# Will this change to a Trainium2 kernel pass its check?

The kernel runs 3 model parts in a row (internlm, longf, tinymoe) on the 8 cores of one Trainium2 chip. It is written with Tile and Bass and kept as a source tree under src/, which a build step joins into one file. The check builds it, runs it in the instruction-level simulator with the race detector on, and compares the outputs with a reference. The source before the change passes.

## The change

~~~diff
--- a/src/internlm/gather.py
+++ b/src/internlm/gather.py
@@ -1,4 +1,4 @@
-from src.common.exchange import send
+from src.common.exchange import send, signal
 from src.common.routes import IDS, order, rank, to_any
 from src.internlm.config import FIRST, GROUP, OWN, tile_of
 def pool(k, i):
@@ -13,6 +13,18 @@
                     send(g, to_any(arm, peer), to[:, 0:FIRST], t.mine[:, 0, lo : lo + FIRST], s.x1r0, s.x1s)
                 elif i == tile_of(peer):
                     send(g, to_any(arm, peer), to[:, FIRST:OWN], t.mine[:, i, 128 * h : 128 * h + 128], s.x1r1, s.x1s)
+def tell(k, name):
+    g, s = k.nc.gpsimd, k.s
+    for arm in g.switch_core_id(n=IDS):
+        signal(g, arm, 0, getattr(s, f"{name}{rank(arm)}"), s.sts)
+def hear_sp(k, names):
+    sp, s = k.nc.sync, k.s
+    for arm in sp.switch_core_id(n=IDS):
+        if rank(arm) == 0:
+            for name in names:
+                for r in range(8):
+                    sp.wait_ge(getattr(s, f"{name}{r}"), 1)
+                    sp.drain()
 def sent_pool(k):
     k.nc.gpsimd.wait_ge(k.s.x1s, 8 * GROUP * (8 + 2 * 4))
 
--- a/src/internlm/plan.py
+++ b/src/internlm/plan.py
@@ -15,8 +15,8 @@
     "wo": (B, (128, 16, 1024), BF), "mixT": (B + 32768, (128, 8, 2, 160), BF),
 }
 LOCAL = "idl con sq tx xe acc rp ra ve kt ke sc mx ex rc nm pt te pv me oo ys nt nv zy".split()
-REMOTE = ["x1r0", "x1r1", "y0c", "y0r"]
-SENT = ["x1s", "y0cs", "y0s"]
+REMOTE = ["x1r0", "x1r1", "y0c", "y0r"] + [f"{n}{r}" for n in ("pa", "pb", "pc") for r in range(8)]
+SENT = ["x1s", "y0cs", "y0s", "sts"]
 def load(k):
     nc, t, ins = k.nc, k.t, k.ins
     x = [(t.x[:, i], ins["internlm_x"][128 * i : 128 * i + 128, :]) for i in range(TILES)]
--- a/src/schedule.py
+++ b/src/schedule.py
@@ -176,6 +176,8 @@
     handover.sent_pool(k)
     handover.halo_pool(k)
     deliver.pool(k)
+    k.nc.gpsimd.wait_ge(k.s.me, 16)
+    gather.tell(k, "pa")
     scatter.pool(k)
 def longf_sp(k):
     lplan.load_up(k)
@@ -218,7 +220,9 @@
     scatter.pool(k)
 def mlp_sp(k):
     lplan.load_down(k)
+    gather.hear_sp(k, ("pa", "pb"))
     mplan.load_pieces(k, 2, 5)
+    gather.hear_sp(k, ("pc",))
 def mlp_pe(k):
     gates.pe(k)
     output.begin_pe(k, 1)
@@ -270,10 +274,15 @@
     enter.scale_dve(k)
     enter.gain_dve(k)
 def mlp_pool(k):
+    k.nc.gpsimd.wait_ge(k.s.xv, 1)
+    gather.tell(k, "pb")
     mlp.share_pool(k)
+    k.nc.gpsimd.wait_ge(k.s.dc, 1)
+    gather.tell(k, "pc")
     parts.pool(k, 0)
     parts.pool(k, 1)
     enter.pool(k)
+    k.nc.gpsimd.wait_ge(k.s.sts, 3)
 def experts_sp(k):
     mplan.load_pieces(k, 5, 15)
 def experts_pe(k):
~~~

## Review

Nothing has been printed yet beyond the change itself, which adds remote signals pa, pb, pc and a counter sts. Which files does src/ hold, and where are plan and schedule, which the change edits, and exchange, from which it imports signal?

~~~text
$ wc -l src/*
    1 src/NAME
  206 src/build.py
   32 src/common/arena.py
   38 src/common/consts.py
    7 src/common/exchange.py
   29 src/common/layernorm.py
   23 src/common/routes.py
   52 src/common/softmax.py
   17 src/common/stream.py
    6 src/common/types.py
    4 src/common/warm.py
   35 src/internlm/attend.py
   25 src/internlm/config.py
   47 src/internlm/deliver.py
   17 src/internlm/gather.py
   22 src/internlm/heads.py
  110 src/internlm/layer.py
   14 src/internlm/norm.py
   38 src/internlm/output.py
   43 src/internlm/plan.py
   47 src/internlm/project.py
   24 src/internlm/turn.py
   38 src/longf/attend.py
   15 src/longf/config.py
   40 src/longf/finish.py
   26 src/longf/handover.py
  156 src/longf/layer.py
   63 src/longf/mlp.py
   38 src/longf/output.py
   29 src/longf/parts.py
   46 src/longf/plan.py
   50 src/longf/project.py
   13 src/longf/scatter.py
   46 src/main.py
  309 src/schedule.py
   13 src/tinymoe/config.py
   20 src/tinymoe/down.py
   44 src/tinymoe/enter.py
   38 src/tinymoe/experts.py
   22 src/tinymoe/gates.py
   77 src/tinymoe/layer.py
   46 src/tinymoe/plan.py
   48 src/tinymoe/reduce.py
 2014 total
~~~

The listing shows src/common/exchange.py with 7 lines. The import of signal in the change depends on that file. What do its lines define, and which arguments does each function take and in which order?

~~~text
$ cat -n src/common/exchange.py | sed -n '1,7p'
1	from src.common.routes import for_signal
2	def send(g, to, out, in_, recv, sent):
3	    pid, rid, mask = to
4	    g.remote_dma(out, in_, recv, sent, pid, rid, mask)
5	def signal(g, arm, peer, recv, sent):
6	    pid, rid, mask = for_signal(arm, peer)
7	    g.remote_sem_update(recv, sent, pid, rid, mask)
~~~

exchange.py defines signal as a remote_sem_update. The change edits src/schedule.py around lines 176, 218 and 270. Which calls surround the added waits in the pool and sync functions around lines 176 and 218?

~~~text
$ cat -n src/schedule.py | sed -n '161,240p'
161	        lattend.turned_act(k, u)
162	def longf_dve(k):
163	    lproject.bias_dve(k)
164	    for n in range(2):
165	        lproject.dve(k, n)
166	    lattend.max_dve(k, 10)
167	    lattend.max_dve(k, 11)
168	    for u in UNITS:
169	        lattend.weigh_dve(k, u)
170	        if u + 2 in UNITS:
171	            lattend.max_dve(k, u + 2)
172	        if u > 10:
173	            lattend.mixed_dve(k, u - 1)
174	    lattend.mixed_dve(k, 15)
175	def longf_pool(k):
176	    handover.sent_pool(k)
177	    handover.halo_pool(k)
178	    deliver.pool(k)
179	    scatter.pool(k)
180	def longf_sp(k):
181	    lplan.load_up(k)
182	    mplan.load_pieces(k, 1, 2)
183	def longf_pe(k):
184	    warm.pe(k, 14, 6)
185	    for n in range(2):
186	        lproject.pe(k, n)
187	    for u in (10, 11, 12):
188	        lattend.scores_pe(k, u)
189	    lattend.turn_pe(k, 10)
190	    lattend.turn_pe(k, 11)
191	    lattend.mix_pe(k, 10)
192	    lattend.scores_pe(k, 13)
193	    lattend.turn_pe(k, 12)
194	    lattend.mix_pe(k, 11)
195	    lattend.scores_pe(k, 14)
196	    lattend.scores_pe(k, 15)
197	    lattend.mix_pe(k, 12)
198	    lattend.turn_pe(k, 13)
199	    for u in (14, 15):
200	        lattend.turn_pe(k, u)
201	        lattend.mix_pe(k, u - 1)
202	    lattend.mix_pe(k, 15)
203	def longf_act(k):
204	    for n in range(2):
205	        lproject.act(k, n)
206	    for step, u in zip("xxtxttxxtxtt", (10, 11, 10, 12, 11, 12, 13, 14, 13, 15, 14, 15)):
207	        (lattend.exp_act if step == "x" else lattend.turned_act)(k, u)
208	def longf_dve(k):
209	    lproject.bias_dve(k)
210	    for n in range(2):
211	        lproject.dve(k, n)
212	    steps = {"m": lattend.max_dve, "w": lattend.weigh_dve, "o": lattend.mixed_dve}
213	    for step, u in zip("mmwmwowommwomwowoo", (10, 11, 10, 12, 11, 10, 12, 11, 13, 14, 13, 12, 15, 14, 13, 15, 14, 15)):
214	        steps[step](k, u)
215	def longf_pool(k):
216	    handover.sent_pool(k)
217	    handover.halo_pool(k)
218	    scatter.pool(k)
219	def mlp_sp(k):
220	    lplan.load_down(k)
221	    mplan.load_pieces(k, 2, 5)
222	def mlp_pe(k):
223	    gates.pe(k)
224	    output.begin_pe(k, 1)
225	    for b in (3, 4, 5):
226	        output.block_pe(k, 1, b)
227	    loutput.pe(k)
228	    output.begin_pe(k, 2)
229	    output.block_pe(k, 2, 6)
230	    loutput.pair_pe(k)
231	    output.block_pe(k, 2, 7)
232	    warm.pe(k, 3, 6)
233	    mlp.turn_pe(k)
234	    warm.pe(k, 14, 6)
235	    for q in range(3):
236	        mlp.up_pe(k, q)
237	    for tile in range(2):
238	        for q in range(3):
239	            mlp.down_pe(k, tile, q)
240	    deliver.pe(k)
~~~

The last part of src/schedule.py, with mlp_pool and the experts functions, has not been printed. What do lines 241 to 309 hold?

~~~text
$ cat -n src/schedule.py | sed -n '241,309p'
241	    warm.pe(k, 16, 5)
242	    finish.pe(k)
243	    warm.pe(k, 8, 5)
244	    enter.pair_pe(k)
245	    warm.pe(k, 3, 5)
246	    enter.pick_pe(k)
247	    warm.pe(k, 14, 5)
248	def mlp_act(k):
249	    loutput.act(k)
250	    k.nc.scalar.preload_act_table_set("gelu_apprx_tanh_and_others")
251	    for q in range(3):
252	        mlp.gelu_act(k, q)
253	    k.nc.scalar.preload_act_table_set("natural_log_exp_and_others")
254	    parts.copy_act(k)
255	    deliver.act(k)
256	    finish.act(k)
257	    enter.squares_act(k)
258	    enter.rms_act(k)
259	def mlp_dve(k):
260	    gates.diagonal_dve(k)
261	    gates.dve(k)
262	    output.dve(k, 1)
263	    loutput.dve(k)
264	    mlp.turned_dve(k)
265	    output.dve(k, 2)
266	    loutput.rest_dve(k)
267	    parts.copy_dve(k)
268	    parts.add_dve(k)
269	    finish.dve(k)
270	    enter.scale_dve(k)
271	    enter.gain_dve(k)
272	def mlp_pool(k):
273	    mlp.share_pool(k)
274	    parts.pool(k, 0)
275	    parts.pool(k, 1)
276	    enter.pool(k)
277	def experts_sp(k):
278	    mplan.load_pieces(k, 5, 15)
279	def experts_pe(k):
280	    for e in range(5):
281	        experts.pe(k, "gate", e)
282	        experts.pe(k, "up", e)
283	        if e:
284	            down.pe(k, e - 1)
285	    down.pe(k, 4)
286	def experts_act(k):
287	    k.nc.scalar.preload_act_table_set("silu_and_others")
288	    for e in range(5):
289	        experts.silu_act(k, e)
290	    reduce.copy_act(k, 1)
291	def experts_dve(k):
292	    for e in range(5):
293	        experts.hidden_dve(k, e)
294	    reduce.copy_dve(k, 0)
295	    reduce.copy_dve(k, 2)
296	    reduce.add_dve(k)
297	def experts_pool(k):
298	    deliver.pool(k)
299	    finish.clear_pool(k)
300	    finish.pool(k)
301	    reduce.clear_pool(k)
302	    finish.arrived_pool(k)
303	    reduce.scatter_pool(k)
304	    reduce.finish_pool(k)
305	ATTENTION = (consts.act, attention_sp, attention_pool, attention_pe, attention_act, attention_dve)
306	LONGF = (longf_sp, longf_pool, longf_pe, longf_act, longf_dve)
307	ARRIVAL = (deliver.arrived_sp,)
308	MLP = (mlp_sp, mlp_pool, mlp_pe, mlp_act, mlp_dve)
309	EXPERTS = (experts_sp, experts_pool, experts_pe, experts_act, experts_dve)
~~~

Lines 175 and 215 of src/schedule.py both define longf_pool; the hunk at 176 touches the first, whose body has deliver.pool, and line 306 names longf_pool once. Hazards: pa never signalled (deadlock), sts short of 3, missing s.me, s.xv or s.dc. How does src/build.py join modules and treat two definitions?

~~~text
$ cat -n src/build.py | sed -n '1,80p'
1	"""Joins the modules under src/ into the graded kernel file: python src/build.py [output file].
2	
3	The modules import each other as usual, by full path: "from src.common.arena import place", "from src.common import arena".
4	The walk starts at src/main.py. In the joined file each module's top-level names get the module's path as a prefix, so two
5	modules may use the same name. Not supported: "import *", imports of src modules inside a function, look-ups of a
6	module's names by string (globals(), getattr on a module), assignments to another module's names.
7	"""
8	import ast
9	import json
10	import sys
11	from pathlib import Path
12	
13	SRC = Path(__file__).resolve().parent
14	NAME = (SRC / "NAME").read_text().strip()
15	FUNCS = (ast.FunctionDef, ast.AsyncFunctionDef, ast.Lambda)
16	COMPS = (ast.ListComp, ast.SetComp, ast.DictComp, ast.GeneratorExp)
17	
18	
19	def path_of(module):
20	    return SRC.parent / (module.replace(".", "/") + ".py")
21	
22	
23	def bound(nodes):
24	    """Names that these statements bind in their own scope."""
25	    out, todo = set(), list(nodes)
26	    while todo:
27	        n = todo.pop()
28	        if isinstance(n, (ast.FunctionDef, ast.AsyncFunctionDef, ast.ClassDef)):
29	            out.add(n.name)
30	        elif isinstance(n, (ast.Import, ast.ImportFrom)):
31	            out |= {(a.asname or a.name).split(".")[0] for a in n.names}
32	        elif isinstance(n, COMPS):
33	            todo += [x for x in ast.walk(n) if isinstance(x, ast.NamedExpr)]
34	        elif not isinstance(n, ast.Lambda):
35	            if isinstance(n, ast.Name) and not isinstance(n.ctx, ast.Load):
36	                out.add(n.id)
37	            if isinstance(n, (ast.ExceptHandler, ast.MatchAs, ast.MatchStar)) and n.name:
38	                out.add(n.name)
39	            todo += ast.iter_child_nodes(n)
40	    return out
41	
42	
43	class Module:
44	    def __init__(self, name):
45	        self.name, self.text = name, path_of(name).read_text()
46	        self.tree = ast.parse(self.text, str(path_of(name)))
47	        self.prefix = "" if name == "src.main" else name.removeprefix("src.").replace(".", "_") + "__"
48	        self.names, self.modules, self.drop, self.edits, self.strong, self.futures = {}, {}, [], [], set(), []
49	        for n in ast.walk(self.tree):
50	            ours = isinstance(n, ast.ImportFrom) and (n.level or (n.module or "").split(".")[0] == "src")
51	            ours = ours or isinstance(n, ast.Import) and any(a.name.split(".")[0] == "src" for a in n.names)
52	            if ours and (n not in self.tree.body or getattr(n, "level", 0)):
53	                sys.exit(f"{path_of(name)}:{n.lineno}: import src modules at the top of the file, by full path")
54	            if ours:
55	                self.drop.append(n)
56	                for a in n.names:
57	                    if isinstance(n, ast.Import):
58	                        if not a.asname:
59	                            sys.exit(f"{path_of(name)}:{n.lineno}: write 'import {a.name} as x'")
60	                        self.modules[a.asname] = a.name
61	                    elif path_of(f"{n.module}.{a.name}").exists():
62	                        self.modules[a.asname or a.name] = f"{n.module}.{a.name}"
63	                    else:
64	                        self.names[a.asname or a.name] = (n.module, a.name, n.lineno)
65	            elif isinstance(n, ast.ImportFrom) and n.module == "__future__":
66	                self.drop.append(n)
67	        self.own = bound(n for n in self.tree.body if n not in self.drop)
68	        self.imports = list(dict.fromkeys([m for m, _, _ in self.names.values()] + list(self.modules.values())))
69	
70	    def resolve(self, name, at):
71	        if name in self.own:
72	            return self.name, self.prefix + name
73	        if name not in self.names:
74	            sys.exit(f"{at}: {self.name} has no name {name}")
75	        module, there, line = self.names[name]
76	        return load(module).resolve(there, f"{path_of(self.name)}:{line}")
77	
78	    def edit(self, line, col, old, new):
79	        if new != old:
80	            self.edits.append((line, col, old, new))
~~~

The first part of src/build.py has been printed. What do lines 81 to 160 do with definitions that occur twice in one module?

~~~text
$ cat -n src/build.py | sed -n '81,160p'
81	
82	    def visit(self, n, scopes, top):
83	        """scopes: the local names of the enclosing functions; top: whether n runs when the module is loaded."""
84	        local = lambda name: any(name in s for s in scopes)
85	        at = f"{path_of(self.name)}:{getattr(n, 'lineno', 0)}"
86	        if isinstance(n, ast.Attribute) and isinstance(n.value, ast.Name) and n.value.id in self.modules and not local(n.value.id):
87	            assert isinstance(n.ctx, ast.Load) and n.lineno == n.end_lineno, f"{at}: not supported"
88	            home, new = load(self.modules[n.value.id]).resolve(n.attr, at)
89	            self.edits.append((n.lineno, n.col_offset, n.end_col_offset, new))
90	            top and self.strong.add(home)
91	            return
92	        if isinstance(n, ast.Name):
93	            if not local(n.id) and (n.id in self.own or n.id in self.names):
94	                home, new = self.resolve(n.id, at)
95	                self.edit(n.lineno, n.col_offset, n.id, new)
96	                top and self.strong.add(home)
97	            return
98	        if isinstance(n, (ast.Import, ast.ImportFrom)):
99	            if not scopes and self.prefix:
100	                for a in n.names:
101	                    short = (a.asname or a.name).split(".")[0]
102	                    if a.asname or "." not in a.name:
103	                        self.edits.append((a.lineno, a.col_offset, a.end_col_offset, f"{a.name} as {self.prefix}{short}"))
104	                    else:
105	                        self.edits.append((a.lineno, a.col_offset, a.end_col_offset, f"{a.name}, {short} as {self.prefix}{short}"))
106	            return
107	        if isinstance(n, ast.Global):
108	            self.edits.append((n.lineno, n.col_offset, n.end_col_offset, "global " + ", ".join(self.prefix + x for x in n.names)))
109	            return
110	        if isinstance(n, (ast.FunctionDef, ast.AsyncFunctionDef, ast.ClassDef)) and not local(n.name) and n.name in self.own:
111	            line = self.text.split("\n")[n.lineno - 1].encode()
112	            self.edit(n.lineno, line.index(n.name.encode(), line.index(b"class " if isinstance(n, ast.ClassDef) else b"def ", n.col_offset) + 4), n.name, self.prefix + n.name)
113	        if isinstance(n, FUNCS):
114	            a = n.args
115	            args = [*a.posonlyargs, *a.args, *a.kwonlyargs, *filter(None, (a.vararg, a.kwarg))]
116	            outer = [*a.defaults, *filter(None, a.kw_defaults), *getattr(n, "decorator_list", ())]
117	            outer += [x for x in (*(y.annotation for y in args), getattr(n, "returns", None)) if x]
118	            for x in outer:
119	                self.visit(x, scopes, top)
120	            body = n.body if isinstance(n.body, list) else [n.body]
121	            mine = bound(body) | {x.arg for x in args}
122	            mine -= {g for x in ast.walk(n) if isinstance(x, ast.Global) for g in x.names}
123	            inner = [s for s in scopes if not isinstance(s, frozenset)] + [mine]
124	            for x in body:
125	                self.visit(x, inner, False)
126	        elif isinstance(n, ast.ClassDef):
127	            for x in (*n.bases, *n.keywords, *n.decorator_list):
128	                self.visit(x, scopes, top)
129	            for x in n.body:
130	                self.visit(x, [*scopes, frozenset(bound(n.body))], top)
131	        elif isinstance(n, COMPS):
132	            self.visit(n.generators[0].iter, scopes, top)
133	            mine = {x.id for g in n.generators for x in ast.walk(g.target) if isinstance(x, ast.Name)}
134	            inner = [s for s in scopes if not isinstance(s, frozenset)] + [mine]
135	            for x in ast.iter_child_nodes(n):
136	                if x is n.generators[0]:
137	                    for y in (x.target, *x.ifs):
138	                        self.visit(y, inner, top)
139	                else:
140	                    self.visit(x, inner, top)
141	        else:
142	            for x in ast.iter_child_nodes(n):
143	                self.visit(x, scopes, top)
144	
145	    def joined(self):
146	        lines = [x.encode() for x in self.text.rstrip("\n").split("\n")]
147	        for line, col, old, new in sorted(set(self.edits), reverse=True):
148	            end = old if isinstance(old, int) else col + len(old.encode())
149	            lines[line - 1] = lines[line - 1][:col] + new.encode() + lines[line - 1][end:]
150	        for n in self.drop:
151	            lines[n.lineno - 1 : n.end_lineno] = [b""] * (n.end_lineno - n.lineno + 1)
152	        return [x.decode() for x in lines]
153	
154	
155	LOADED = {}
156	
157	
158	def load(name):
159	    if name not in LOADED:
160	        if not path_of(name).exists():
~~~

The tail of src/build.py, lines 161 to 206, has not been printed. Which rules there could drop, rename or refuse a function such as the first longf_pool?

~~~text
$ cat -n src/build.py | sed -n '161,206p'
161	            sys.exit(f"no such module: {name}")
162	        LOADED[name] = Module(name)
163	        for m in LOADED[name].imports:
164	            load(m)
165	    return LOADED[name]
166	
167	
168	def main():
169	    load("src.main")
170	    for m in LOADED.values():
171	        for n in m.tree.body:
172	            if n not in m.drop:
173	                m.visit(n, [], True)
174	
175	    def needs(a, b, seen):  # whether loading a needs b loaded first
176	        seen.add(a)
177	        return any(x == b or (x not in seen and needs(x, b, seen)) for x in LOADED[a].strong - {a})
178	
179	    order, begun = [], set()
180	
181	    def place(name):
182	        begun.add(name)
183	        m = LOADED[name]
184	        for x in (*m.imports, *sorted(m.strong)):
185	            if x not in begun and (x in m.strong or not any(needs(x, y, set()) for y in begun - set(order))):
186	                place(x)
187	        order.append(name)
188	
189	    for name in ["src.main", *LOADED]:
190	        if name not in begun:
191	            place(name)
192	    out, where = ['"""Built by src/build.py from the modules under src/: edit those."""', "from __future__ import annotations"], []
193	    for name in order:
194	        out.append(f"# ---- {name}")
195	        where.append((len(out), name.replace(".", "/") + ".py"))
196	        out += LOADED[name].joined()
197	    target = Path(sys.argv[1]) if len(sys.argv) > 1 else SRC.parent / f"tile_{NAME}.py"
198	    text = "\n".join(out) + "\n"
199	    compile(text, str(target), "exec")
200	    target.write_text(text)
201	    Path("lines_" + target.name + ".json").write_text(json.dumps(where))
202	    print(f"{target.name}: {len(order)} modules, {len(out)} lines")
203	
204	
205	if __name__ == "__main__":
206	    main()
~~~

src/main.py is named as the root of the join and has 46 lines. How does it allocate the semaphores of LOCAL, REMOTE and SENT, and in which order does it run the groups of engine functions?

~~~text
$ cat -n src/main.py | sed -n '1,46p'
1	from types import SimpleNamespace
2	from src import schedule
3	from src.common import arena, consts, stream
4	from src.internlm import plan as internlm
5	from src.longf import plan as longf
6	from src.tinymoe import plan as tinymoe
7	EIGHT = ("core_a", "core_b", "hbm")
8	FOUR = ("core_b", "hbm")
9	def input_shard_spec():
10	    return {
11	        **{f"internlm_{n}": (None, EIGHT) for n in ("w_q", "w_k", "w_v")},
12	        **{f"longf_{n}": (None, FOUR) for n in ("w_q", "w_k", "w_v", "w_up")}, "longf_w_down": (FOUR, None),
13	        **{f"longf_{n}": (FOUR,) for n in ("b_q", "b_k", "b_v", "b_up")},
14	        **{f"tinymoe_{n}": (EIGHT, None, None) for n in ("w_gate", "w_up", "w_down")}, "tinymoe_gates": (None, EIGHT),
15	    }
16	def section(k, name, begun, outputs, programs):
17	    k.t.used.clear()
18	    done = {}
19	    with k.tc.tile_critical(name=name, done=done):
20	        if begun:
21	            k.nc.sync.nop().then_inc(begun, 1)
22	        for program in programs:
23	            program(k)
24	        if begun:
25	            done[begun, 1] = [k.every, *(k.t.tensors[n] for n in sorted(k.t.used - set(outputs)))]
26	        done.update({(sem, 1): [k.t.tensors[n]] for n, sem in outputs.items()})
27	def tile_stack_internlm_longf_tinymoe_kernel(tc, ins, outs):
28	    nc = tc.nc
29	    k = SimpleNamespace(nc=nc, tc=tc, ins=ins, outs=outs)
30	    k.ring, k.big = stream.semaphores(tc)
31	    k.t = arena.place(nc, {**consts.PLACES, **internlm.PLACES, **longf.PLACES, **tinymoe.PLACES})
32	    k.bank, k.bank16, k.every = arena.banks(nc)
33	    sems = {n: tc.alloc_semaphore(n, fresh=True) for n in internlm.REMOTE + longf.REMOTE + tinymoe.REMOTE}
34	    sems |= {n: tc.alloc_semaphore(n) for n in internlm.LOCAL + longf.LOCAL + tinymoe.LOCAL + internlm.SENT + longf.SENT + tinymoe.SENT}
35	    sems |= {n: tc.alloc_semaphore(n) for n in ("go1", "go2", "go3", "go4", "y0d", "y1d", "y2d")}
36	    k.s = SimpleNamespace(**sems)
37	    section(k, "attention", k.s.go1, {}, schedule.ATTENTION)
38	    section(k, "longf", k.s.go2, {}, schedule.LONGF)
39	    section(k, "mlp", k.s.go3, {}, schedule.MLP)
40	    section(k, "experts", k.s.go4, {"y1": k.s.y1d, "y2": k.s.y2d}, schedule.EXPERTS)
41	    section(k, "arrival", None, {"y0": k.s.y0d}, schedule.ARRIVAL)
42	    first = nc.sync.dma_start(outs[0].rearrange("(i p) n -> p i n", p=128), k.t.y0)
43	    for h in range(2):
44	        nc.scalar.dma_start(outs[1].rearrange("(r t) (h n) -> h t r n", t=64, h=2)[h], k.t.y1[64 * h : 64 * h + 64])
45	    with tc.issue_after(first.ins):
46	        nc.sync.dma_start(outs[2][:], k.t.y2)
~~~

The waits that the change adds to src/schedule.py name s.me, s.xv, s.dc and s.sts. Where does src/ list, increment or wait for the semaphores me, xv and dc?

~~~text
$ grep -rnE '\b(LOCAL|REMOTE|SENT)\b|s\.(me|xv|dc|sts)\b|\b(xv|dc)\b|longf_pool' src
src/tinymoe/gates.py:17:    pe.wait_ge(s.me, FIRST_UNIT + UNITS)
src/tinymoe/down.py:11:            pe.wait_ge(s.dc, 1)
src/tinymoe/plan.py:15:LOCAL = "gp gq rq xs hp hw mg mu sl sb hd dw yy pd pa su zy2".split()
src/tinymoe/plan.py:16:REMOTE = ["x5r", "x6r", "x7r"]
src/tinymoe/plan.py:17:SENT = ["x5s", "x6s", "x7s"]
src/main.py:33:    sems = {n: tc.alloc_semaphore(n, fresh=True) for n in internlm.REMOTE + longf.REMOTE + tinymoe.REMOTE}
src/main.py:34:    sems |= {n: tc.alloc_semaphore(n) for n in internlm.LOCAL + longf.LOCAL + tinymoe.LOCAL + internlm.SENT + longf.SENT + tinymoe.SENT}
src/schedule.py:175:def longf_pool(k):
src/schedule.py:215:def longf_pool(k):
src/schedule.py:306:LONGF = (longf_sp, longf_pool, longf_pe, longf_act, longf_dve)
src/internlm/layer.py:27:        xv = xt[:].rearrange("t (p c) -> t c p", c=NC)
src/internlm/layer.py:31:                nc.tensor.transpose(pt[:, c], xv[:, 8 * b + c], k.ident[:])
src/internlm/plan.py:17:LOCAL = "idl con sq tx xe acc rp ra ve kt ke sc mx ex rc nm pt te pv me oo ys nt nv zy".split()
src/internlm/plan.py:18:REMOTE = ["x1r0", "x1r1", "y0c", "y0r"]
src/internlm/plan.py:19:SENT = ["x1s", "y0cs", "y0s"]
src/internlm/attend.py:32:    softmax.mix_pe(k, u, k.bank[7][:, 0:128], [k.t.v[:, j] for j in range(i + 1)], [(k.s.ve, i + 1), (k.s.me, u)])
src/internlm/gather.py:6:    g.wait_ge(s.me, GROUP * (i + 1))
src/common/softmax.py:52:    copy(dst, mix).then_inc(k.s.me, 1)
src/longf/parts.py:8:    k.nc.vector.tensor_copy(k.t.part2[:, 0], output_of(k, 0)).then_inc(k.s.dc, 1)
src/longf/parts.py:14:    g.wait_ge(s.dd if tile else s.dc, 1)
src/longf/mlp.py:16:    k.nc.vector.tensor_copy(k.t.x1T.rearrange("p c h t -> p (c h t)"), k.bank16[4][:, 0:HALF]).then_inc(k.s.xv, 1)
src/longf/mlp.py:19:    g.wait_ge(s.xv, 1)
src/longf/mlp.py:29:        pe.wait_ge(s.me, FIRST_UNIT + UNITS)
src/longf/plan.py:18:LOCAL = "bb lk lq ld la lo st pr rs ct xb xf xt xv up ge dn dc dd zz yb zy1".split()
src/longf/plan.py:19:REMOTE = ["x2r0", "x2r1", "x2o", "x2h", "x3r", "x4r", "x4b", "y1c", "y1r"]
src/longf/plan.py:20:SENT = ["x2s", "x2hs", "x3s", "x4s", "y1cs", "y1s"]
src/longf/attend.py:35:    softmax.mix_pe(k, u, mix_bank(k, u), [k.t.vv[:, j, 64 * h : 64 * h + 64] for j in range(n // 128)], [(k.s.me, max(u - 1, FIRST_UNIT))])
src/longf/scatter.py:6:    g.wait_ge(s.me, FIRST_UNIT + UNITS)
~~~

build.py keeps both definitions under one prefixed name, and its read lines drop only imports, so the later longf_pool at 215, without deliver.pool and without the pa call, likely prevails. s.me, s.xv and s.dc exist. How does src/internlm/deliver.py count sent signals?

~~~text
$ cat -n src/internlm/deliver.py | sed -n '1,47p'
1	from src.common.exchange import send, signal
2	from src.common.routes import CORES, EIGHT, IDS, order, rank, to_any
3	from src.internlm.config import BLOCKS, FIRST, GROUP, UNITS, columns_of, tile_of
4	def clear_dve(k):
5	    dve, s = k.nc.vector, k.s
6	    dve.wait_ge(s.pv, UNITS)
7	    dve.memset(k.t.y0, 0.0).then_inc(s.zy, 1)
8	def credit_pool(k):
9	    g, s = k.nc.gpsimd, k.s
10	    g.wait_ge(s.zy, 1)
11	    for arm in g.switch_core_id(n=IDS):
12	        for peer in order(0) if rank(arm) == 0 else ():
13	            signal(g, arm, peer, s.y0c, s.y0cs)
14	def pe(k):
15	    pe, t, s = k.nc.tensor, k.t, k.s
16	    pe.wait_ge(s.ys, 4)
17	    pe.wait_ge(s.ge, 2)
18	    for src, bank, n in ((t.yT, 2, 128), (t.yT0, 3, FIRST)):
19	        for b in range(BLOCKS):
20	            last = pe.transpose(k.bank16[bank][0:n, 128 * b : 128 * b + 128], src[:, b], t.ident)
21	        last.then_inc(s.nt, 1)
22	def act(k):
23	    a, t, s = k.nc.scalar, k.t, k.s
24	    a.wait_ge(s.x1s, 8 * GROUP * (8 + 2 * 4))
25	    for n, (dst, bank, rows) in enumerate(((t.yn, 2, 128), (t.yn0, 3, FIRST))):
26	        a.wait_ge(s.nt, n + 1)
27	        src = k.bank16[bank][0:rows]
28	        a.copy(dst[:, 0:384].rearrange("t (q b) -> t b q", b=3), src[:, 0:384].rearrange("t (b q) -> t b q", b=3))
29	        a.copy(dst[:, 384:1024], src[:, 384:1024]).then_inc(s.nv, 1)
30	def pool(k):
31	    g, t, s = k.nc.gpsimd, k.t, k.s
32	    g.wait_ge(s.nv, 2)
33	    g.wait_ge(s.y0c, 1)
34	    for arm in g.switch_core_id(n=IDS):
35	        i, first = tile_of(rank(arm)), FIRST * (tile_of(rank(arm)) - 1)
36	        for lo, at, n in columns_of(rank(arm)):
37	            send(g, to_any(arm, 0), t.y0[:, i, lo : lo + n], t.yn[:, at : at + n], s.y0r, s.y0s)
38	            send(g, to_any(arm, 0), t.y0[first : first + FIRST, 0, lo : lo + n], t.yn0[:, at : at + n], s.y0r, s.y0s)
39	def arrived_sp(k):
40	    sp, s = k.nc.sync, k.s
41	    sp.wait_ge(s.y0s, EIGHT * 4)
42	    for arm in sp.switch_core_id(n=IDS):
43	        if rank(arm) == 0:
44	            sp.wait_ge(s.y0cs, CORES)
45	            sp.wait_ge(s.y0r, EIGHT * CORES * 4)
46	    sp.clobber_nop([sp.lower_ap(k.t.y0)])
47	    sp.nop().then_inc(s.y0d, 1)
~~~

deliver.py lines 11 to 13 and 44 show eight signals against a wait of CORES, one count each, so pb and pc alone likely bring sts to 2, short of 3. tell and hear_sp are new functions; whether anything else in src/ raises a semaphore with a name built from pa, pb or pc is still to be shown. Which lines of src/ use getattr or the strings pa, pb and pc?

~~~text
$ grep -rnE 'getattr|\bp[abc][0-7]?\b|sem_inc|sem_clear|\.sts' src
src/tinymoe/down.py:14:            last = pe.matmul(y, t.hid3[:, e % 2, f], getattr(t, f"piece{j}")[:, f, 512 * b : 512 * b + 512], start=e == 0 and f == 0, stop=False, skip_group_check=True)
src/tinymoe/experts.py:17:    w, acc = getattr(t, f"piece{j}"), rows(k, kind, e)
src/tinymoe/reduce.py:18:    k.nc.scalar.copy(k.t.part[:, 512 * b : 512 * b + 512], k.bank[b][0:TOKENS]).then_inc(k.s.pa, 1)
src/tinymoe/reduce.py:21:    for sem, value, peers in ((s.pd, 1, range(0, 2)), (s.pa, 1, range(2, 5)), (s.pd, 2, range(5, 8))):
src/tinymoe/plan.py:15:LOCAL = "gp gq rq xs hp hw mg mu sl sb hd dw yy pd pa su zy2".split()
src/tinymoe/plan.py:38:        dst, src = getattr(k.t, f"piece{j}"), k.ins["tinymoe_w_" + kind][e]
src/internlm/project.py:17:            last = pe.matmul(acc[:, a:b], t.hT[:, i % 2, c], getattr(t, w)[:, c], start=c == 0 and n == 0, stop=c == CHUNKS - 1, skip_group_check=True)
src/common/arena.py:25:    def __getattr__(self, name):
src/common/routes.py:10:    there = PhysicalAddress.from_phys(int(arm) - arm.pa.phys + logical_to_physical_core_id(arm.logical - rank(arm) + peer))
src/common/routes.py:11:    return there.pnc, there.rid, get_fabric().get_dma_mask(arm.pa.rid, int(arm.pa.se_id), there.rid, int(there.se_id))
src/longf/handover.py:12:            send(g, to_near(arm, peer), t.lx[:, l, me % 2], t.yT[:, 0:3], getattr(s, f"x2r{l}"), s.x2s)
src/longf/project.py:19:    pe.wait_ge(getattr(s, f"x2r{l}"), SIXTEEN * OWNERS)
src/build.py:6:module's names by string (globals(), getattr on a module), assignments to another module's names.
src/build.py:52:            if ours and (n not in self.tree.body or getattr(n, "level", 0)):
src/build.py:85:        at = f"{path_of(self.name)}:{getattr(n, 'lineno', 0)}"
src/build.py:116:            outer = [*a.defaults, *filter(None, a.kw_defaults), *getattr(n, "decorator_list", ())]
src/build.py:117:            outer += [x for x in (*(y.annotation for y in args), getattr(n, "returns", None)) if x]
~~~

Only tinymoe/reduce.py line 18 raises s.pa, a different name from pa0 to pa7. Does the check on the changed kernel stop on the waits for pa and sts?

## Verdict

1. The change adds signals pa, pb, pc from each core to core 0, waits for them on core 0's sync engine in mlp_sp, and ends mlp_pool with a wait for sts at 3.
2. src/schedule.py defines longf_pool twice, at 175 and at 215. The hunk follows deliver.pool at 178, so tell for pa goes into the first. build.py gives both the same prefixed name and drops imports only; at run time the later definition is the one LONGF at 306 holds. It has no deliver.pool and no tell.
3. No other line raises pa0 to pa7: the one raise that the grep for pa shows is that of s.pa in tinymoe/reduce.py 18, another semaphore. Core 0's sync engine therefore likely stops at pa0 in mlp_sp, ahead of load_pieces(2, 5).
4. pb and pc are one remote_sem_update each. In deliver.py 11 to 13 and 44, eight signals meet CORES in y0cs, the sender's counter, so a signal likely counts 1 there; the sender's sts likely gains 1 from each of pb and pc, ending at 2. The pool wait for 3 likely hangs on every core.
5. Waits on xv and dc: mlp.py 16 and parts.py 8 raise them on the vector engine.
6. The missing pa weighs most: deadlock.

Forecast: deadlock.

## The check

~~~text
tile_stack_internlm_longf_tinymoe.py: 38 modules, 1525 lines
E   concourse.bass_interp.DeadlockException: Deadlock detected!
Core 1 deadlocked waiting for Sem228 (sts), sem=2 is_ge 3 in I-22243
Core 1 deadlocked waiting for Sem227 (y0s), sem=0 is_ge 32 in I-22439:  SP EventSemaphore wait:S[y0s]>=32 wait:S[go2]>=1  layer=timed_kernel
Core 1 deadlocked waiting for Sem243 (y1d), sem=0 is_ge 1 in I-22086: ACT DMACopy wait:S[y1d]>=1 out=[dt.bfloat16@out_1_set:[[768, 64], [49152, 8], [1, 384]]] in=[dt.bfloat16@timed_kernel/y1_165_set:[[3072, 64], [384, 8], [1, 384]]] queue=qActDynamicHW mode=Copy oob_is_err=True cce_op=AluOpType.bypass single_packet=False ant_dge_precooked=False  update:S[DMAHW0_88]+=16 layer=timed_kernel
Core 1 deadlocked waiting for Sem97 (barrier_Pool_Activation_PE_DVE_SP_release), sem=0 is_ge 1 in I-22375:  PE EventSemaphore wait:S[barrier_Pool_Activation_PE_DVE_SP_release]>=1  update:S[barrier_Pool_Activation_PE_DVE_SP_release]--1 layer=timed_kernel
Core 1 deadlocked waiting for Sem159 (x6r), sem=0 is_ge 64 in I-21909: DVE TensorTensor wait:S[x6r]>=64 out=[dt.float32@timed_kernel/s1_171_set:[[768, 96], [1, 768]]] in=[dt.float32@timed_kernel/got_172_set:[[1536, 96], [1, 768]], dt.float32@timed_kernel/got_172_set+768:[[1536, 96], [1, 768]]] op=AluOpType.add  update:S[su]++1 layer=timed_kernel
(cores stuck: [0, 1, 2, 3, 4, 5, 6, 7]; every core's waits and its program are in check.log)
1 failed
~~~

## Finding the cause

The run stalled as forecast: core 1's sts stands at 2 against a wait of 3, and the cores 0 to 7 are stuck. Core 0's own waits were not in the excerpt. Which of the semaphores sts, pa, pb and pc do the lines for core 0 and the other cores in check.log name?

~~~text
$ grep -rnE 'Core [0-7] deadlocked waiting for Sem[0-9]+ \((sts|pa[0-7]|pb[0-7]|pc[0-7])\)' check.log
17: Core 1 deadlocked waiting for Sem228 (sts), sem=2 is_ge 3 in instruction I-22243
7829: Core 7 deadlocked waiting for Sem228 (sts), sem=2 is_ge 3 in instruction I-22243
9038: Core 2 deadlocked waiting for Sem228 (sts), sem=2 is_ge 3 in instruction I-22243
18775: Core 0 deadlocked waiting for Sem125 (pa0), sem=0 is_ge 1 in instruction I-13562
18776: Core 0 deadlocked waiting for Sem228 (sts), sem=2 is_ge 3 in instruction I-22243
20797: Core 3 deadlocked waiting for Sem228 (sts), sem=2 is_ge 3 in instruction I-22243
20881: Core 5 deadlocked waiting for Sem228 (sts), sem=2 is_ge 3 in instruction I-22243
20965: Core 4 deadlocked waiting for Sem228 (sts), sem=2 is_ge 3 in instruction I-22243
21049: Core 6 deadlocked waiting for Sem228 (sts), sem=2 is_ge 3 in instruction I-22243
~~~

A move of the pa lines into the live longf_pool would put the wait for s.me ahead of scatter.pool. What does src/longf/scatter.py wait for, and can that wait already stand on the same count?

~~~text
$ cat -n src/longf/scatter.py | sed -n '1,13p'
1	from src.common.exchange import send
2	from src.common.routes import IDS, order, rank, to_near
3	from src.longf.config import FIRST_UNIT, HEADS, LOCAL_TOKEN, UNITS
4	def pool(k):
5	    g, t, s = k.nc.gpsimd, k.t, k.s
6	    g.wait_ge(s.me, FIRST_UNIT + UNITS)
7	    for arm in g.switch_core_id(n=IDS):
8	        me = rank(arm)
9	        for peer in order(me)[::2]:
10	            lo = LOCAL_TOKEN[peer]
11	            for h in range(HEADS):
12	                head = HEADS * (me % 4) + h
13	                send(g, to_near(arm, peer), t.mixo[64 * (head % 2) : 64 * (head % 2) + 64, head // 2], t.lmix[:, h, lo : lo + 64], s.x3r, s.x3s)
~~~

The wait for s.me compares with 16, while scatter.py uses FIRST_UNIT + UNITS. Which values does src/longf/config.py give to these two names?

~~~text
$ cat -n src/longf/config.py | sed -n '1,15p'
1	from src.internlm.config import LOADS as BEFORE
2	WIDTH, HEADS, HEAD = 768, 3, 64
3	CHUNKS = 6
4	HIDDEN = 6
5	MATES = 4
6	HALF = 384
7	OWNERS = 2
8	FIRST_UNIT = 10
9	UNITS = 6
10	SCALE = 0.125
11	LOCAL_TILE = ({1: 0, 2: 1}, {4: 0, 3: 1})
12	LOCAL_TOKEN = (0, 64, 128, 192, 128, 192, 0, 64)
13	LOAD_QKV, LOAD_BQK, LOAD_BV, LOAD_BO, LOAD_VEC, LOAD_BUP, LOAD_BDOWN = (BEFORE + n for n in (2, 6, 7, 8, 16, 17, 18))
14	LOADS = 19
15	BIG_O, BIG_UP, BIG_DOWN = 4, 6, 8
~~~

On core 0 the sync engine waits for pa and pb ahead of load_pieces(2, 5), so those loads must not be needed for pa or pb. Which ring and credits does src/tinymoe/plan.py give the pieces?

~~~text
$ cat -n src/tinymoe/plan.py | sed -n '1,46p'
1	from src.common import stream
2	from src.common.arena import R1, R2, R4, SLOTS
3	from src.common.routes import EIGHT
4	from src.common.types import BF, F32
5	from src.internlm.config import TILES
6	from src.tinymoe.config import BIG_PIECES, CHUNKS, LOAD_GATES, PIECES, SOURCES, WIDTH
7	PLACES = {
8	    "h": (R1 + 41600, (128, 3, 12, 32), BF), "y2": (R2 + 28288, (96, 1536), BF), "part": (R2 + 3712, (96, 1536), F32),
9	    "sg": (R2 + 19072, (128, 2, 4, 96), F32), "hid3": (R2 + 12928, (128, 2, 4, 96), BF), "s1": (R2 + 35200, (96, 4, 192), F32),
10	    "got": (R4, (96, 8, 192), F32), "gm": (R4 + 6400, (128, 12), BF), "gt": (R4 + 6432, (96, 5), BF),
11	    "gtf": (R4 + 6464, (96, 5), F32), "gb": (R4 + 6496, (128, 5, 96), F32), "xn": (R4 + 8416, (128, 384), BF), "hown": (R4 + 9184, (128, 12, 32), BF),
12	    "tb": (R4 + 9952, (96, 192), BF), "diag": (R2 + 3712, (96, 5, 96), BF),
13	    **{f"piece{j}": (SLOTS[j % len(SLOTS)], (128, 4, 1536) if kind == "down" else (128, 12, 512), BF) for j, (kind, _) in enumerate(PIECES)},
14	}
15	LOCAL = "gp gq rq xs hp hw mg mu sl sb hd dw yy pd pa su zy2".split()
16	REMOTE = ["x5r", "x6r", "x7r"]
17	SENT = ["x5s", "x6s", "x7s"]
18	EARLY = 5
19	def room(k, j):
20	    s = k.s
21	    if j == 0:
22	        return [(s.tx, 2 * TILES), (s.sq, 3 * TILES), (s.acc, TILES)]
23	    if j == 1:
24	        return [(s.lk, 2), (s.lq, 2)]
25	    if j < 4:
26	        return [(s.oo, 3), (s.up, 1)]
27	    if j == 4:
28	        return [(s.zz, 1)]
29	    entered = [(s.x5r, EIGHT * SOURCES)]
30	    if j < 9:
31	        return [(s.lo, 1), (s.up, 3), (s.dn, 2), *entered]
32	    return [(s.mg, 1), (s.mu, 1), (s.mg, 2), (s.mu, 2), (s.dw, 1), (s.mg, 3)][j - 9 : j - 8]
33	def load_small(k):
34	    stream.small(k.nc, k.ring, LOAD_GATES, [(k.t.gt, k.ins["tinymoe_gates"][:]), (k.t.gm, k.ins["tinymoe_g_m"].rearrange("(p c) -> p c", c=CHUNKS))])
35	def load_pieces(k, lo, hi):
36	    for j in range(lo, hi):
37	        kind, e = PIECES[j]
38	        dst, src = getattr(k.t, f"piece{j}"), k.ins["tinymoe_w_" + kind][e]
39	        if kind == "down":
40	            src = src.rearrange("(f p) n -> p f n", p=128)
41	            parts = [(dst[:, :, lo : lo + 512], src[:, :, lo : lo + 512]) for lo in range(0, WIDTH, 512)]
42	        else:
43	            src = src.rearrange("(p c) n -> p c n", c=CHUNKS)
44	            of = lambda ap, c: ap.rearrange("p (a b) n -> p b a n", b=3)[:, c] if j < EARLY else ap[:, 4 * c : 4 * c + 4]
45	            parts = [(of(dst, c), of(src, c)) for c in range(3)]
46	        stream.large(k.nc, k.big, BIG_PIECES[j], [(parts, room(k, j))])
~~~

The wait for s.dc in mlp_pool stands between share_pool and parts.pool. What does src/longf/parts.py require before dc rises, and does the pool engine feed it later?

~~~text
$ cat -n src/longf/parts.py | sed -n '1,29p'
1	from src.common.exchange import send
2	from src.common.routes import IDS, SIXTEEN, order, rank, to_near
3	from src.common.types import ALU
4	from src.longf.config import HALF, MATES
5	from src.longf.mlp import output_of
6	def copy_dve(k):
7	    k.nc.vector.wait_ge(k.s.dn, 1)
8	    k.nc.vector.tensor_copy(k.t.part2[:, 0], output_of(k, 0)).then_inc(k.s.dc, 1)
9	def copy_act(k):
10	    k.nc.scalar.wait_ge(k.s.dn, 2)
11	    k.nc.scalar.copy(k.t.part2[:, 1], output_of(k, 1)).then_inc(k.s.dd, 1)
12	def pool(k, tile):
13	    g, t, s = k.nc.gpsimd, k.t, k.s
14	    g.wait_ge(s.dd if tile else s.dc, 1)
15	    for arm in g.switch_core_id(n=IDS):
16	        me = rank(arm)
17	        for peer in order(me)[::2]:
18	            rows = slice(64 * (peer % 2), 64 * (peer % 2) + 64)
19	            for h in range(2 if peer % MATES // 2 == tile else 0):
20	                send(g, to_near(arm, peer), t.got2[64 * h : 64 * h + 64, me % MATES], t.part2[rows, tile, HALF * h : HALF * h + HALF], s.x4b, s.x4s)
21	def add_dve(k):
22	    dve, t, zz = k.nc.vector, k.t, k.s.zz
23	    dve.wait_ge(k.s.x4b, SIXTEEN * 2 * MATES)
24	    dve.tensor_tensor(t.sum2, t.got2[:, 0:2], t.got2[:, 2:4], ALU.add).then_inc(zz, 1)
25	    dve.wait_ge(k.s.xf, 1)
26	    dve.wait_ge(zz, 1)
27	    dve.tensor_tensor(t.x1, t.x1, t.sum2[:, 0], ALU.add).then_inc(zz, 1)
28	    dve.wait_ge(zz, 2)
29	    dve.tensor_tensor(t.x1, t.x1, t.sum2[:, 1], ALU.add).then_inc(zz, 1)
~~~

The two definitions of longf_pool decide where the edits go. How do the lines of the changed src/schedule.py from 174 to 226 read?

~~~text
$ cat -n src/schedule.py | sed -n '174,226p'
174	    lattend.mixed_dve(k, 15)
175	def longf_pool(k):
176	    handover.sent_pool(k)
177	    handover.halo_pool(k)
178	    deliver.pool(k)
179	    k.nc.gpsimd.wait_ge(k.s.me, 16)
180	    gather.tell(k, "pa")
181	    scatter.pool(k)
182	def longf_sp(k):
183	    lplan.load_up(k)
184	    mplan.load_pieces(k, 1, 2)
185	def longf_pe(k):
186	    warm.pe(k, 14, 6)
187	    for n in range(2):
188	        lproject.pe(k, n)
189	    for u in (10, 11, 12):
190	        lattend.scores_pe(k, u)
191	    lattend.turn_pe(k, 10)
192	    lattend.turn_pe(k, 11)
193	    lattend.mix_pe(k, 10)
194	    lattend.scores_pe(k, 13)
195	    lattend.turn_pe(k, 12)
196	    lattend.mix_pe(k, 11)
197	    lattend.scores_pe(k, 14)
198	    lattend.scores_pe(k, 15)
199	    lattend.mix_pe(k, 12)
200	    lattend.turn_pe(k, 13)
201	    for u in (14, 15):
202	        lattend.turn_pe(k, u)
203	        lattend.mix_pe(k, u - 1)
204	    lattend.mix_pe(k, 15)
205	def longf_act(k):
206	    for n in range(2):
207	        lproject.act(k, n)
208	    for step, u in zip("xxtxttxxtxtt", (10, 11, 10, 12, 11, 12, 13, 14, 13, 15, 14, 15)):
209	        (lattend.exp_act if step == "x" else lattend.turned_act)(k, u)
210	def longf_dve(k):
211	    lproject.bias_dve(k)
212	    for n in range(2):
213	        lproject.dve(k, n)
214	    steps = {"m": lattend.max_dve, "w": lattend.weigh_dve, "o": lattend.mixed_dve}
215	    for step, u in zip("mmwmwowommwomwowoo", (10, 11, 10, 12, 11, 10, 12, 11, 13, 14, 13, 12, 15, 14, 13, 15, 14, 15)):
216	        steps[step](k, u)
217	def longf_pool(k):
218	    handover.sent_pool(k)
219	    handover.halo_pool(k)
220	    scatter.pool(k)
221	def mlp_sp(k):
222	    lplan.load_down(k)
223	    gather.hear_sp(k, ("pa", "pb"))
224	    mplan.load_pieces(k, 2, 5)
225	    gather.hear_sp(k, ("pc",))
226	def mlp_pe(k):
~~~

check.log lines 17 to 21049 show every core's sts at 2 of 3 and core 0 at pa0; scatter.py line 6 already waits for 10 + 6 = 16 in s.me; plan.py room ties piece 4 to zz, which parts.py raises after a wait for x4b, the semaphore of pool sends that wait for dc (tile 0) or dd (tile 1). Does moving the pa lines into the live longf_pool end the stall?

The message names sts at 2 against 3 on all eight cores, and pa0 at 0 against 1 on core 0. The added lines 179 and 180 of src/schedule.py, the wait for s.me and gather.tell for pa, stand in the longf_pool defined at 175. A second longf_pool at 217 replaces that definition before LONGF names it, so the pa signals are absent from the built program. Core 0's sync engine waits for pa0 at gather.hear_sp in mlp_sp, line 223, ahead of load_pieces(2, 5). On each core pb and pc add one count each to sts, which gives 2, while mlp_pool's last wait asks for 3. The hunk at 176 of the change set this off by editing the replaced definition.

~~~diff
--- a/src/schedule.py
+++ b/src/schedule.py
@@ -176,8 +176,6 @@
     handover.sent_pool(k)
     handover.halo_pool(k)
     deliver.pool(k)
-    k.nc.gpsimd.wait_ge(k.s.me, 16)
-    gather.tell(k, "pa")
     scatter.pool(k)
 def longf_sp(k):
     lplan.load_up(k)
@@ -217,6 +215,8 @@
 def longf_pool(k):
     handover.sent_pool(k)
     handover.halo_pool(k)
+    k.nc.gpsimd.wait_ge(k.s.me, 16)
+    gather.tell(k, "pa")
     scatter.pool(k)
 def mlp_sp(k):
     lplan.load_down(k)
~~~

Every core should send pa once s.me reaches 16, so pa0 to pa7 should reach 1 on core 0 and sts should reach 3 on each core. The kernel likely passes; the likeliest other outcome is a new stall around core 0's sync engine.

~~~text
tile_stack_internlm_longf_tinymoe.py: 38 modules, 1525 lines
Relative error of output 0 in the simulator: 3.439e-03
Relative error of output 1 in the simulator: 5.692e-03
Relative error of output 2 in the simulator: 6.726e-03
1 passed
~~~

The fix was run again with one part left out at a time (lines of the changed kernel):
- src/schedule.py:179: not needed, the check passes without it.
- src/schedule.py:220: needed, the last part left.

What is left of the fix, which passes:

~~~diff
--- a/src/schedule.py
+++ b/src/schedule.py
@@ -217,6 +217,8 @@
 def longf_pool(k):
     handover.sent_pool(k)
     handover.halo_pool(k)
+    k.nc.gpsimd.wait_ge(k.s.me, 16)
+    gather.tell(k, "pa")
     scatter.pool(k)
 def mlp_sp(k):
     lplan.load_down(k)
~~~

## Why

src/schedule.py defines longf_pool twice, and the change put its wait for s.me and gather.tell for pa into the first. The later definition, at line 217 of the changed file, replaces it before LONGF names it, so no core signalled pa. In the failing run core 0 waited for pa0 at 0 against 1, and all eight cores held sts at 2 against mlp_pool's 3. With the two lines in the later definition the check passed, with or without the copy in the first. One edit supplied the signal missing from both waits, so the runs do not isolate whether either would stall the kernel alone. In these runs the waits for pa0 and sts stalled while tell for pa stood only in the replaced longf_pool; the source before, without those waits, and the version with tell in the later one passed.

Read before the verdict: src/common/exchange.py:1-7, src/schedule.py:161-240, src/schedule.py:241-309, src/build.py:1-80, src/build.py:81-160, src/build.py:161-206, src/main.py:1-46, src/internlm/deliver.py:1-47.
